# Will this change to a Trainium2 kernel pass its check?

The kernel runs 3 model parts in a row (tinystar, lstm, stablelm) on the 8 cores of one Trainium2 chip. It is written with Tile and Bass and kept as a source tree under src/, which a build step joins into one file. The check builds it, runs it in the instruction-level simulator with the race detector on, and compares the outputs with a reference. The source before the change passes.

## The change

~~~diff
--- a/src/common/norm.py
+++ b/src/common/norm.py
@@ -1,6 +1,7 @@
+from src.common import transpose
+from src.common.arena import Span
 from src.common.kit import ACT, ALU, BF16, F32
-from src.common.arena import Span
-P, STATS, AGGR = 128, 6, 2
+P, STATS = 128, 6
 def spans(prefix, width, first, last):
     return [
         Span(f"{prefix}_stats", [P, 8, STATS], F32, first, last),
@@ -18,12 +19,15 @@
     nc.gpsimd.tensor_tensor(out=mom[:, 2:3], in0=mom[:, 1:2], in1=k.consts.minus_half[:], op=ALU.pow)
     nc.vector.tensor_scalar(out=unit[:], in0=x, scalar1=mom[:, 0:1], scalar2=mom[:, 2:3], op0=ALU.subtract, op1=ALU.mult)
     return unit
-def gain_bias(k, out, ps, gain, bias, n, source=lambda i: i):
-    nc = k.nc
-    for i in range(n):
-        s = source(i)
+def turned(k, prefix, unit, out, gain, bias, blocks, spread=False):
+    nc, halves = k.nc, [k.arena.bank(f"{prefix}_norm", [P, blocks // 2, P], BF16, nth=n) for n in range(2)]
+    for i in range(blocks):
+        transpose.block(k, halves[i % 2][:, i // 2, :], unit, i, blocks if spread else 1)
+    for i in range(out.shape[1]):
+        src, g, b = halves[i % 2][:, i % blocks // 2, :], gain[:, i : i + 1], bias[:, i : i + 1]
         if i % 2:
-            nc.scalar.activation(out=out[:, i, :], in_=ps[:, s * P : (s + 1) * P], func=ACT.Identity, scale=gain[:, i : i + 1], bias=bias[:, i : i + 1])
-            continue
-        k.mark = nc.vector.tensor_scalar(out=out[:, i, :], in0=ps[:, s * P : (s + 1) * P], scalar1=gain[:, i : i + 1], scalar2=bias[:, i : i + 1], op0=ALU.mult, op1=ALU.add)
+            nc.scalar.activation(out=out[:, i, :], in_=src, func=ACT.Identity, scale=g, bias=b)
+        else:
+            nc.vector.tensor_scalar(out=out[:, i, :], in0=src, scalar1=g, scalar2=b, op0=ALU.mult, op1=ALU.add)
+    return out
 
--- a/src/common/transpose.py
+++ b/src/common/transpose.py
@@ -1,8 +1,8 @@
 P = 128
+def block(k, out, src, i, step=1):
+    view = src[:].rearrange("p (f n) -> p n f", n=step)[:, i, :] if step > 1 else src[:, i * P : (i + 1) * P]
+    k.nc.tensor.transpose(out, view, k.consts.ident[:])
 def blocks(k, out, src, n):
     for i in range(n):
-        k.nc.tensor.transpose(out[:, i * P : (i + 1) * P], src[:, i * P : (i + 1) * P], k.consts.ident[:])
-def spread_blocks(k, out, src, n):
-    for i in range(n):
-        k.nc.tensor.transpose(out[:, i * P : (i + 1) * P], src[:].rearrange("p (f n) -> p n f", n=n)[:, i, :], k.consts.ident[:])
+        block(k, out[:, i * P : (i + 1) * P], src, i)
 
--- a/src/schedule.py
+++ b/src/schedule.py
@@ -29,7 +29,10 @@
     with k.exchange.session({f"kv{i}": k.arena.tile(f"t_kv_all{i}")[:] for i in range(LAYERS)}):
         for layer in range(LAYERS):
             hT = t_qkv.normed(k, layer, 0, x_in if layer == 0 else None)
-            every = t_qkv.keys_values(k, layer, hT)
+            with by_hand(k, "PE"):
+                every = t_qkv.keys_values(k, layer, hT)
+                qz, out = t_qkv.queries(k, layer, hT)
+                warm.products(k, WARM_EXCHANGE, 1)
             if layer == 0:
                 t_load.mask(k)
                 t_load.blanks(k)
@@ -43,8 +46,6 @@
                 l_load.input_weight(k)
             else:
                 l_load.weights(k)
-            qz, out = t_qkv.queries(k, layer, hT)
-            warm.products(k, WARM_EXCHANGE, 1, out)
             keys, values = t_qkv.spread(k, every)
             mixT = attend.attend(k, qz, keys, values)
             out = t_project.attention_out(k, layer, mixT)
--- a/src/stablelm/plan.py
+++ b/src/stablelm/plan.py
@@ -3,7 +3,7 @@
 from src.common.kit import BF16, CORES, F32
 from src.stablelm.config import CHUNK, CHUNKS, HALF, HEAD, HI, K, LO, LOADS, OWN, OWN_WIDTH, P, PAST, ROT, SCORES, SEQS, TURNS
 PARAM_ROWS = 2 * K
-BANKS = {"s_params": (6,), "s_norm": (6,), "s_qkv": (4,), "s_qT": (6,), "s_scores": (7,), "s_soft": (4,), "s_pT": (7,), "s_new": (6,), "s_values": (4,), "s_out": (4,)}
+BANKS = {"s_params": (6,), "s_norm": (6, 7), "s_qkv": (4,), "s_qT": (6,), "s_scores": (7,), "s_soft": (4,), "s_pT": (7,), "s_new": (6,), "s_values": (4,), "s_out": (4,)}
 def spans():
     out = norm.spans("s", HALF, "l2", "l2") + params.spans("s", PARAM_ROWS, "hand", "hand", "l2")
     out += [
--- a/src/stablelm/qkv.py
+++ b/src/stablelm/qkv.py
@@ -1,15 +1,10 @@
-from src.common import norm, transpose
-from src.common.kit import BF16
+from src.common import norm
 from src.stablelm.config import EPS, HALF, K, KHALF, OWN_WIDTH, P
 CUTS = ((0, 512), (512, 3 * OWN_WIDTH))
 def normed(k):
-    a = k.arena
+    a, p = k.arena, k.params["s"]
     unit = norm.centre(k, "s", a.tile("s_x")[:].rearrange("p c f -> p (c f)"), HALF, EPS, 512)
-    ps = a.bank("s_norm", [P, HALF], BF16)
-    transpose.blocks(k, ps, unit, KHALF)
-    hT, p = a.tile("s_hT"), k.params["s"]
-    norm.gain_bias(k, hT, ps, p.col("g_a"), p.col("b_a"), K, lambda i: i % KHALF)
-    return hT
+    return norm.turned(k, "s", unit, a.tile("s_hT"), p.col("g_a"), p.col("b_a"), KHALF)
 def start(k):
     ps, bias = k.arena.bank("s_qkv", [P, 3 * OWN_WIDTH]), k.arena.tile("s_b_qkv")
     for lo, hi in CUTS:
--- a/src/tinystar/load.py
+++ b/src/tinystar/load.py
@@ -15,7 +15,8 @@
     x_in = a.tile("t_x_in")
     view = k.ins["tinystar_x"].rearrange("(i c j) d -> i c j d", i=BLOCKS, c=CORES)
     for i in range(BLOCKS):
-        nc.scalar.dma_start(out=x_in[RUN * i : RUN * (i + 1), :], in_=view[i, bass.ds(k.pid_act, 1), :, :].rearrange("c j d -> (c j) d"))
+        queue, pid = (nc.sync, k.pid) if i % 2 else (nc.scalar, k.pid_act)
+        queue.dma_start(out=x_in[RUN * i : RUN * (i + 1), :], in_=view[i, bass.ds(pid, 1), :, :].rearrange("c j d -> (c j) d"))
     nc.gpsimd.tensor_copy(a.tile("t_x")[:], x_in[:])
     return x_in
 def vectors(k):
--- a/src/tinystar/plan.py
+++ b/src/tinystar/plan.py
@@ -7,8 +7,8 @@
 FIRST, LAST, END = "t0.norm", "t1.down", "hand"
 PARAM_ROWS = LAYERS * KW + LAYERS * KH + LAYERS
 BANKS = {
-    "t_params": (7,), "t_norm": (7, 5), "t_q": (0,), "t_kv": (2,), "t_vT": (3,), "t_scores": tuple(range(6)), "t_small": (6, 7),
-    "t_out": (0,), "t_up": (0, 1, 2, 3), "t_rows": (6,), "t_y0": (5,), "warm": (4, 6, 7),
+    "t_params": (7,), "t_norm": (5, 4), "t_q": (0,), "t_kv": (2,), "t_vT": (3,), "t_scores": tuple(range(6)), "t_small": (6, 7),
+    "t_out": (0,), "t_up": (0, 1, 2, 3), "t_rows": (6,), "t_y0": (5,), "warm": (3, 6, 7),
 }
 def spans():
     a, z = "setup", LAST
--- a/src/tinystar/qkv.py
+++ b/src/tinystar/qkv.py
@@ -1,14 +1,10 @@
-from src.common import norm, transpose
+from src.common import norm
 from src.common.kit import ALU, BF16, F32
 from src.tinystar.config import BLOCKS, CHUNKS, EPS, HEAD, KW, NORM_CHUNK, P, RUN, WIDTH
 def normed(k, layer, which, x=None):
-    a = k.arena
+    a, cols = k.arena, k.arena.tile("t_norms")
     unit = norm.centre(k, "t", (x or a.tile("t_x"))[:], WIDTH, EPS, NORM_CHUNK)
-    ps = a.bank("t_norm", [P, WIDTH], BF16, nth=which)
-    transpose.spread_blocks(k, ps, unit, KW)
-    hT, cols = a.fresh("t_hT"), a.tile("t_norms")
-    norm.gain_bias(k, hT, ps, cols[:, 2 * which, layer], cols[:, 2 * which + 1, layer], KW)
-    return hT
+    return norm.turned(k, "t", unit, a.fresh("t_hT"), cols[:, 2 * which, layer], cols[:, 2 * which + 1, layer], KW, spread=True)
 def keys_values(k, layer, hT):
     nc, a = k.nc, k.arena
     w = k.stream.take(f"kv{layer}")
~~~

## Review

The diff moves the keys, the queries and the warm products into a by_hand block for PE and drops out from warm.products and k.mark from norm.py. Where are by_hand, warm.products, k.mark, WARM_EXCHANGE, gain_bias and spread_blocks defined and used in src/?

~~~text
$ grep -rnE 'by_hand|warm\.|def products|\.mark\b|WARM_|gain_bias|spread_blocks|norm\.(spans|AGGR)|AGGR' src
src/tinystar/plan.py:15:    out = norm.spans("t", WIDTH, FIRST, z) + params.spans("t", PARAM_ROWS, a, "t0.norm", z)
src/tinystar/attend.py:2:from src.common.order import by_hand
src/tinystar/attend.py:25:    with by_hand(k, "PE", "DVE", "ACT", "POOL"):
src/tinystar/qkv.py:8:    transpose.spread_blocks(k, ps, unit, KW)
src/tinystar/qkv.py:10:    norm.gain_bias(k, hT, ps, cols[:, 2 * which, layer], cols[:, 2 * which + 1, layer], KW)
src/schedule.py:4:from src.common.order import by_hand
src/schedule.py:15:    return consts.spans("setup", "end") + warm.spans("setup", "l2") + stream.spans("setup", RING_LAST) + t_plan.spans() + l_plan.spans() + s_plan.spans()
src/schedule.py:17:WARM_NORM, WARM_EXCHANGE = 12, 12
src/schedule.py:47:            warm.products(k, WARM_EXCHANGE, 1, out)
src/schedule.py:51:            warm.products(k, WARM_NORM, 0, out)
src/schedule.py:53:            ffn.mlp(k, layer, hT, WARM_NORM if layer + 1 < LAYERS else 0)
src/schedule.py:62:    with k.exchange.session(slots), by_hand(k, "PE", "DVE", "ACT", "POOL"):
src/schedule.py:64:        warm.products(k, WARM_EXCHANGE, 2)
src/schedule.py:85:                warm.products(k, WARM_EXCHANGE, 2)
src/schedule.py:116:            warm.products(k, WARM_EXCHANGE, 2)
src/schedule.py:159:    warm.clear(k)
src/common/transpose.py:5:def spread_blocks(k, out, src, n):
src/common/norm.py:3:P, STATS, AGGR = 128, 6, 2
src/common/norm.py:21:def gain_bias(k, out, ps, gain, bias, n, source=lambda i: i):
src/common/norm.py:28:        k.mark = nc.vector.tensor_scalar(out=out[:, i, :], in0=ps[:, s * P : (s + 1) * P], scalar1=gain[:, i : i + 1], scalar2=bias[:, i : i + 1], op0=ALU.mult, op1=ALU.add)
src/common/warm.py:8:def products(k, count, place, behind=None):
src/common/order.py:3:def by_hand(k, *names):
src/stablelm/score.py:30:    def products(chunk):
src/stablelm/plan.py:8:    out = norm.spans("s", HALF, "l2", "l2") + params.spans("s", PARAM_ROWS, "hand", "hand", "l2")
src/stablelm/value.py:27:    def products(chunk):
src/stablelm/qkv.py:11:    norm.gain_bias(k, hT, ps, p.col("g_a"), p.col("b_a"), K, lambda i: i % KHALF)
src/stablelm/qkv.py:18:def products(k, ps, hT, blocks):
~~~

The grep listed the uses: by_hand is defined at src/common/order.py:3, warm.products at src/common/warm.py:8 and k.mark is set at norm.py:28 with no reader in the list. How does schedule.py order the session, the keys, the queries and the loads around the hunk of the diff?

~~~text
$ cat -n src/schedule.py | sed -n '1,75p'
1	from src.common import consts, stream, warm
2	from src.common.arena import Arena
3	from src.common.exchange import Exchange
4	from src.common.order import by_hand
5	from src.common.stream import Stream
6	from src.lstm import load as l_load, plan as l_plan, project as l_project, start as l_start, step as l_step
7	from src.lstm.config import PAIR, PARTS, STEPS
8	from src.stablelm import inputs as s_inputs, load as s_load, plan as s_plan, project as s_project, qkv as s_qkv, rope, score, soft, value
9	from src.stablelm.config import CHUNKS, HELD, K as K_BLOCKS, LOADS, SCORES, TURNS, VALUES
10	from src.tinystar import attend, ffn, finish, load as t_load, plan as t_plan, project as t_project, qkv as t_qkv
11	from src.tinystar.config import LAYERS, P, RUN
12	STAGES = ["setup"] + [f"t{i}.{s}" for i in range(LAYERS) for s in ("norm", "qkv", "attend", "proj", "up", "down")]
13	STAGES += ["hand"] + [f"l{s}" for s in range(STEPS)] + ["end"]
14	def all_spans():
15	    return consts.spans("setup", "end") + warm.spans("setup", "l2") + stream.spans("setup", RING_LAST) + t_plan.spans() + l_plan.spans() + s_plan.spans()
16	RING_LAST = {i: "t1.proj" for i in range(2, 6)} | {i: "t1.up" for i in range(6, 12)} | {i: "t1.down" for i in (0, 1, 12, 13, 14, 15)}
17	WARM_NORM, WARM_EXCHANGE = 12, 12
18	def flat(tile, lead):
19	    names = " ".join("abc"[: len(tile.shape) - lead])
20	    return tile[:].rearrange(f"p r {names} -> p r ({names})") if len(tile.shape) > 3 else tile[:]
21	def tinystar(k, ahead):
22	    x_in = t_load.tokens(k)
23	    t_load.norms(k)
24	    t_load.weights(k, 0, "kv")
25	    k.stream.hold(x_in[P - RUN :])
26	    t_load.weights(k, 0, "q")
27	    t_load.weights(k, 0, "o")
28	    t_load.vectors(k)
29	    with k.exchange.session({f"kv{i}": k.arena.tile(f"t_kv_all{i}")[:] for i in range(LAYERS)}):
30	        for layer in range(LAYERS):
31	            hT = t_qkv.normed(k, layer, 0, x_in if layer == 0 else None)
32	            every = t_qkv.keys_values(k, layer, hT)
33	            if layer == 0:
34	                t_load.mask(k)
35	                t_load.blanks(k)
36	            k.stream.hold(every)
37	            for part in ("o", "up", "down")[layer == 0 :]:
38	                t_load.weights(k, layer, part)
39	            if layer == 0:
40	                for part in ("kv", "q"):
41	                    t_load.weights(k, 1, part)
42	                s_load.weights(k)
43	                l_load.input_weight(k)
44	            else:
45	                l_load.weights(k)
46	            qz, out = t_qkv.queries(k, layer, hT)
47	            warm.products(k, WARM_EXCHANGE, 1, out)
48	            keys, values = t_qkv.spread(k, every)
49	            mixT = attend.attend(k, qz, keys, values)
50	            out = t_project.attention_out(k, layer, mixT)
51	            warm.products(k, WARM_NORM, 0, out)
52	            hT = t_qkv.normed(k, layer, 1)
53	            ffn.mlp(k, layer, hT, WARM_NORM if layer + 1 < LAYERS else 0)
54	            if layer == 1:
55	                ahead.loads("down", None)
56	    return finish.rounded(k)
57	def lstm(k, y0, y0T, between):
58	    slots = {n: flat(k.arena.tile(f"l_xT{n[1]}"), 2) for n in ("x1", "x2")}
59	    slots |= {f"state{s}": k.arena.tile(f"l_state{s}")[:] for s in range(1, STEPS + 1)}
60	    slots |= {"x3": k.arena.tile("s_x")[:], "mixT": flat(k.arena.tile("s_mixT_all"), 2)}
61	    slots |= {"y0": finish.buffer(k), "y2": s_project.buffer(k)} | {f"y1{n}": l_project.buffer(k, n) for n in range(len(PARTS))}
62	    with k.exchange.session(slots), by_hand(k, "PE", "DVE", "ACT", "POOL"):
63	        l_start.inputs(k, y0T)
64	        warm.products(k, WARM_EXCHANGE, 2)
65	        twice = l_start.state(k)
66	        l_start.own_block(k)
67	        between.turns("hand")
68	        states, banks = [k.arena.tile("l_state0")[:]], l_step.input_parts(k, 0)
69	        for s in range(STEPS):
70	            if s == 2:
71	                l_project.step_rows(k, 1, states[2])
72	                s_inputs.gather(k)
73	            l_step.state_part(k, s, banks, states[s])
74	            mine, twice = l_step.cell(k, s, banks, twice)
75	            states.append(l_step.spread(k, s, mine))
~~~

The grep listed src/tinystar/qkv.py as a user of the gain_bias function that the diff removes, and the diff puts its keys_values and queries into by_hand. Which PE, DVE and DMA instructions do keys_values, queries and spread issue, and on which tiles and banks?

~~~text
$ cat -n src/tinystar/qkv.py | sed -n '1,70p'
1	from src.common import norm, transpose
2	from src.common.kit import ALU, BF16, F32
3	from src.tinystar.config import BLOCKS, CHUNKS, EPS, HEAD, KW, NORM_CHUNK, P, RUN, WIDTH
4	def normed(k, layer, which, x=None):
5	    a = k.arena
6	    unit = norm.centre(k, "t", (x or a.tile("t_x"))[:], WIDTH, EPS, NORM_CHUNK)
7	    ps = a.bank("t_norm", [P, WIDTH], BF16, nth=which)
8	    transpose.spread_blocks(k, ps, unit, KW)
9	    hT, cols = a.fresh("t_hT"), a.tile("t_norms")
10	    norm.gain_bias(k, hT, ps, cols[:, 2 * which, layer], cols[:, 2 * which + 1, layer], KW)
11	    return hT
12	def keys_values(k, layer, hT):
13	    nc, a = k.nc, k.arena
14	    w = k.stream.take(f"kv{layer}")
15	    ps = a.bank("t_kv", [P, P])
16	    for i in range(KW):
17	        for n in range(2):
18	            nc.tensor.matmul(ps[n * HEAD : (n + 1) * HEAD, :], lhsT=w[:, n, i, :], rhs=hT[:, i, :], start=i == 0, stop=i == KW - 1)
19	    mine = a.fresh("t_kv")
20	    nc.vector.tensor_scalar(out=mine[:], in0=ps[:], scalar1=k.params["t"].col("b_kv", layer, 1), scalar2=None, op0=ALU.add)
21	    return k.exchange.gather(f"kv{layer}", mine[:])
22	def queries(k, layer, hT):
23	    nc, a = k.nc, k.arena
24	    w = [k.stream.take(f"q{layer}{half}") for half in range(2)]
25	    ps = a.bank("t_q", [P, KW, P])
26	    for n in range(KW):
27	        for i in range(KW):
28	            out = nc.tensor.matmul(ps[:, n, :], lhsT=w[i // 3][:, i % 3, n * P : (n + 1) * P], rhs=hT[:, i, :], start=i == 0, stop=i == KW - 1)
29	    qz, bias = a.tile("t_qz"), k.params["t"].col("b_q", layer * KW, KW)
30	    for h in range(2):
31	        rows = slice(h * HEAD, (h + 1) * HEAD)
32	        for lo, hi in ((0, 4), (4, KW)):
33	            spread = bias[rows, lo:hi].unsqueeze(2).to_broadcast([HEAD, hi - lo, P])
34	            nc.vector.tensor_tensor(out=qz[rows, lo:hi, h, :], in0=ps[rows, lo:hi, :], in1=spread, op=ALU.add)
35	    return qz, out
36	def spread(k, every):
37	    nc, a = k.nc, k.arena
38	    keys, vT, values = a.fresh("t_keys"), a.fresh("t_vT"), a.tile("t_values")
39	    order = lambda t: t.rearrange("p i c (r j) -> p i (c r) j", j=RUN)
40	    src = every.rearrange("p r (i j) -> p i r j", j=RUN)
41	    nc.vector.tensor_copy(order(keys[0:HEAD]), src[0:HEAD])
42	    nc.scalar.copy(out=order(keys[HEAD:P]), in_=src[0:HEAD])
43	    nc.gpsimd.tensor_copy(order(vT[HEAD:P]), src[HEAD:P])
44	    ps = a.bank("t_vT", [P, BLOCKS, CHUNKS, HEAD], BF16)
45	    for i in range(BLOCKS):
46	        for c in range(CHUNKS):
47	            nc.tensor.transpose(ps[:, i, c, :], vT[HEAD:P, i, c, :], k.consts.ident[HEAD:P, HEAD:P])
48	    nc.vector.tensor_copy(values[:, :, :, 0:HEAD], ps[:])
49	    return keys, values
~~~

The grep pointed to src/common/order.py:3 for by_hand, which the diff newly wraps around keys_values, queries and the warm products. What does by_hand force on the PE?

~~~text
$ cat -n src/common/order.py | sed -n '1,40p'
1	from concourse import mybir
2	ENGINES = {"PE": mybir.EngineType.PE, "DVE": mybir.EngineType.DVE, "ACT": mybir.EngineType.Activation, "POOL": mybir.EngineType.Pool, "SP": mybir.EngineType.SP}
3	def by_hand(k, *names):
4	    return k.tc.manual_schedule(engines={ENGINES[n] for n in names})
5	def behind(k, later, earlier, why):
6	    info = mybir.DependencyInfo(mybir.DependencyClass.NoSync, mybir.DependencyReason.DATA)
7	    one = lambda x: x if hasattr(x, "name") else x.ins
8	    k.tc.add_manual_dep(one(later), one(earlier).name, info, reason=why)
~~~

The grep pointed to src/common/warm.py:8 for products, whose fourth argument the diff drops in schedule.py. Which memory do the products read and write, and what does the behind argument order?

~~~text
$ cat -n src/common/warm.py | sed -n '1,40p'
1	from src.common.arena import Span
2	from src.common.kit import BF16
3	P, COLS = 128, 512
4	def spans(first, last):
5	    return [Span("zeros", [P, COLS], BF16, first, last)]
6	def clear(k):
7	    k.nc.gpsimd.memset(k.arena.tile("zeros")[:], 0.0)
8	def products(k, count, place, behind=None):
9	    zeros, ps = k.arena.tile("zeros"), k.arena.bank("warm", [P, COLS], nth=place)
10	    def issue():
11	        for _ in range(count):
12	            k.nc.tensor.matmul(ps[:], lhsT=zeros[:, 0:P], rhs=zeros[:], start=True, stop=True)
13	    if behind is None:
14	        issue()
15	    else:
16	        with k.tc.issue_after(behind.ins):
17	            issue()
~~~

With behind unset, the warm products follow at lines 13 and 14 of warm.py at bank place 1; by_hand wraps tc.manual_schedule, whose effect on waits those lines did not show. The diff puts half of the x_in loads on nc.sync, so which queue carries tokens, norms, weights and the mask in src/tinystar/load.py, and with what registers?

~~~text
$ cat -n src/tinystar/load.py | sed -n '1,60p'
1	import numpy as np
2	import concourse.bass as bass
3	from src.common.kit import ALU, BF16, CORES, F32
4	from src.common.params import Params
5	from src.tinystar import peak
6	from src.tinystar.config import BLOCKS, CHUNKS, DOWN_ROWS, HEAD, HIDDEN, KH, KW, LAYERS, MASKED, P, RUN, UP_COLS, WIDTH
7	NORMS = ("g_a", "b_a", "g_m", "b_m")
8	def norms(k):
9	    raw, cols = k.arena.tile("t_norms_in"), k.arena.tile("t_norms")
10	    for i, name in enumerate(NORMS):
11	        k.nc.sync.dma_start(out=raw[:, i], in_=k.ins[f"tinystar_{name}"].rearrange("l (p k) -> p l k", p=P))
12	    k.nc.scalar.copy(out=cols[:], in_=raw[:])
13	def tokens(k):
14	    a, nc = k.arena, k.nc
15	    x_in = a.tile("t_x_in")
16	    view = k.ins["tinystar_x"].rearrange("(i c j) d -> i c j d", i=BLOCKS, c=CORES)
17	    for i in range(BLOCKS):
18	        nc.scalar.dma_start(out=x_in[RUN * i : RUN * (i + 1), :], in_=view[i, bass.ds(k.pid_act, 1), :, :].rearrange("c j d -> (c j) d"))
19	    nc.gpsimd.tensor_copy(a.tile("t_x")[:], x_in[:])
20	    return x_in
21	def vectors(k):
22	    rows = lambda name: k.ins[f"tinystar_{name}"].rearrange("l (n p) -> (l n) p", p=P)
23	    entries = [("b_q", LAYERS * KW, [(rows("b_q"), 0, 0)]), ("b_up", LAYERS * KH, [(rows("b_up"), 0, 0)])]
24	    entries += [("b_kv", LAYERS, [(k.ins["tinystar_b_k"], 0, 0), (k.ins["tinystar_b_v"], 0, HEAD)])]
25	    k.params["t"] = Params(k, "t", entries)
26	    bias = k.arena.tile("t_bias")
27	    for i, name in enumerate(("b_o", "b_down")):
28	        src = k.ins[f"tinystar_{name}"].rearrange("l d -> (l d)").unsqueeze(0)
29	        k.nc.sync.dma_start(out=bias[:, i * LAYERS * WIDTH : (i + 1) * LAYERS * WIDTH], in_=src)
30	def mask(k):
31	    a, nc = k.arena, k.nc
32	    table = nc.inline_tensor(np.repeat(RUN * np.arange(CORES), P).reshape(CORES, P).astype(np.float32), name="core_table")
33	    nc.sync.dma_start(out=a.tile("t_core")[:], in_=table[bass.ds(k.pid, 1), :].rearrange("o p -> p o"))
34	    order = a.tile("t_order")
35	    nc.gpsimd.iota(order[:], pattern=[[P, CHUNKS], [-1, RUN]], base=0, channel_multiplier=1, allow_small_or_imprecise_dtypes=True)
36	    nc.gpsimd.tensor_scalar(out=a.tile("t_mask")[:], in0=order[:], scalar1=a.tile("t_core")[:], scalar2=MASKED, op0=ALU.is_gt, op1=ALU.mult)
37	def blanks(k):
38	    k.nc.gpsimd.memset(k.arena.tile("t_qz")[:], 0.0)
39	    k.nc.gpsimd.memset(k.arena.tile("t_values")[:], 1.0)
40	    peak.constants(k)
41	def weights(k, layer, part):
42	    w = lambda name: k.ins[f"tinystar_w_{name}"][layer]
43	    by_k = lambda ap: ap.rearrange("(k p) n -> p k n", p=P)
44	    by_p = lambda ap: ap.rearrange("(p k) n -> p k n", p=P)
45	    s = k.stream
46	    if part == "kv":
47	        s.ring(f"kv{layer}", [P, 2, KW, HEAD], (0, by_p(w("k"))), (1, by_p(w("v"))))
48	    if part in ("q", "o"):
49	        view = (by_p if part == "q" else by_k)(w(part))
50	        for half in range(2):
51	            s.ring(f"{part}{layer}{half}", [P, KW // 2, WIDTH], (None, view[:, half * KW // 2 : (half + 1) * KW // 2, :]))
52	    if part == "up":
53	        for i in range(HIDDEN // UP_COLS):
54	            s.ring(f"up{layer}{i}", [P, KW, UP_COLS], (None, by_p(w("up"))[:, :, i * UP_COLS : (i + 1) * UP_COLS]))
55	    if part == "down":
56	        for i in range(KH // DOWN_ROWS):
57	            s.ring(f"down{layer}{i}", [P, DOWN_ROWS, WIDTH], (None, by_k(w("down"))[:, i * DOWN_ROWS : (i + 1) * DOWN_ROWS, :]))
~~~

The lines of schedule.py showed k.stream.hold(x_in[P - RUN :]) at line 25 and hold(every) at line 36, and qkv.py takes from the stream, now before hold(every). What does src/common/stream.py do in hold and take, and on which queue?

~~~text
$ cat -n src/common/stream.py | sed -n '1,60p'
1	from src.common.arena import Span
2	from src.common.kit import BF16
3	from src.common.order import behind
4	SLOTS, SLOT_ELEMS = 16, 3072
5	DEPTH = 4
6	def spans(first, last):
7	    return [Span(f"ring{i}", [128, SLOT_ELEMS], BF16, first, last[i]) for i in range(SLOTS)]
8	def corner(ap):
9	    return ap[(slice(0, 1),) * len(ap.shape)]
10	class Stream:
11	    def __init__(self, k):
12	        self.k, self.live, self.gate, self.last = k, {}, None, None
13	        self.slots = self.loads = 0
14	        self.sems = [k.tc.alloc_semaphore(f"stream{i}") for i in range(DEPTH)]
15	    def hold(self, arrived):
16	        self.gate = arrived
17	    def load(self, tile, *parts):
18	        k, sem = self.k, self.sems[self.loads % DEPTH]
19	        if self.gate is not None:
20	            k.nc.gpsimd.tensor_copy(out=corner(tile[:]), in_=corner(self.gate))
21	            self.gate = None
22	        with k.tc.tile_critical(name=f"load{self.loads}", done={(sem, 16 * len(parts)): [tile[:]]}) as section:
23	            for out, src in parts:
24	                k.nc.sync.dma_start(out=out, in_=src).then_inc(sem, 16)
25	        if self.last is not None:
26	            behind(k, section, self.last, "stream order")
27	        self.last = section
28	        self.loads += 1
29	    def ring(self, name, shape, *parts):
30	        tile = self.k.arena.fresh(f"ring{self.slots % SLOTS}", shape, BF16)
31	        self.slots += 1
32	        self.load(tile, *[(tile[:] if cut is None else tile[:, cut], src) for cut, src in parts])
33	        self.live[name] = tile
34	    def take(self, name):
35	        return self.live.pop(name)
~~~

The lines of src/tinystar/qkv.py showed banks and fresh tiles taken from the arena, and the diff gives t_norm and s_norm two halves with nth. How does src/common/arena.py place banks by BANKS, nth and size, and does it release or guard a bank shared by two names?

~~~text
$ cat -n src/common/arena.py | sed -n '1,80p'
1	import random
2	import concourse.bass as bass
3	from concourse import mybir
4	SBUF_LIMIT = 192 * 1024
5	BANK_BYTES = 2048
6	ALIGN = 64
7	WIDTH = {mybir.dt.float32: 4, mybir.dt.int32: 4, mybir.dt.uint32: 4, mybir.dt.bfloat16: 2}
8	def per_partition(shape, dtype):
9	    n = WIDTH[dtype]
10	    for d in shape[1:]:
11	        n *= d
12	    return n
13	class Span:
14	    def __init__(self, name, shape, dtype, first, last, at=None):
15	        self.name, self.shape, self.dtype = name, list(shape), dtype
16	        self.first, self.last, self.at = first, last, at
17	        self.bytes = -(-per_partition(shape, dtype) // ALIGN) * ALIGN
18	def lay(order, live):
19	    done, found = [], {}
20	    for s in order:
21	        a, b = live[s.name]
22	        at = s.at or 0
23	        for lo, hi in sorted((found[o.name], found[o.name] + o.bytes) for o in done if live[o.name][0] <= b and a <= live[o.name][1]):
24	            if at + s.bytes <= lo:
25	                break
26	            assert s.at is None or hi <= at, f"{s.name} is pinned on used bytes"
27	            at = max(at, hi)
28	        found[s.name] = at
29	        done.append(s)
30	    return found, max(found[s.name] + s.bytes for s in order)
31	def place(spans, stages):
32	    index = {s: i for i, s in enumerate(stages)}
33	    live = {s.name: (index[s.first], index[s.last]) for s in spans}
34	    shake, best = random.Random(1), None
35	    for n in range(400):
36	        weight = {s.name: s.bytes * shake.uniform(1 - n / 400, 1) for s in spans}
37	        found, top = lay(sorted(spans, key=lambda s: (s.at is None, -weight[s.name], live[s.name][0])), live)
38	        best = min(best or (top, found), (top, found), key=lambda x: x[0])
39	        if best[0] <= SBUF_LIMIT:
40	            return best[1]
41	    raise AssertionError(f"the plan takes {best[0]} bytes of a partition, {SBUF_LIMIT} are there")
42	class Arena:
43	    def __init__(self, tc, ctx, spans, stages, banks):
44	        assert len({s.name for s in spans}) == len(spans), "two spans share a name"
45	        self.spans = {s.name: s for s in spans}
46	        self.offsets = place(spans, stages)
47	        self.sbuf = ctx.enter_context(tc.tile_pool(name="arena", bufs=1))
48	        self.psum = ctx.enter_context(tc.tile_pool(name="banks", bufs=1, space=bass.MemoryType.PSUM))
49	        self.made, self.count, self.banks = {}, 0, banks
50	    def tile(self, name):
51	        if name not in self.made:
52	            s = self.spans[name]
53	            self.made[name] = self.sbuf.tile(s.shape, s.dtype, name=name, tag=name, offset=self.offsets[name])
54	        return self.made[name]
55	    def fresh(self, name, shape=None, dtype=None):
56	        s = self.spans[name]
57	        self.count += 1
58	        shape, dtype = shape or s.shape, dtype or s.dtype
59	        assert per_partition(shape, dtype) <= s.bytes, f"{name}: {shape} does not fit"
60	        label = f"{name}_{self.count}"
61	        return self.sbuf.tile(list(shape), dtype, name=label, tag=label, offset=self.offsets[name])
62	    def bank(self, name, shape, dtype=mybir.dt.float32, nth=0):
63	        places = self.banks[name]
64	        number, n = places[nth % len(places)], per_partition(shape, dtype)
65	        assert number * BANK_BYTES + n <= 8 * BANK_BYTES
66	        self.count += 1
67	        label = f"{name}_{self.count}"
68	        return self.psum.tile(list(shape), dtype, name=label, tag=label, offset=number * BANK_BYTES)
~~~

The lines of schedule.py showed the exchange session at line 29 around the gather of keys_values, which the diff moves into by_hand for the PE. Which semaphores and waits does the gather in src/common/exchange.py issue?

~~~text
$ cat -n src/common/exchange.py | sed -n '1,80p'
1	from contextlib import contextmanager
2	from concourse.libnrt import CoreAddress, get_dma_mask_from_physical
3	from concourse.replica_groups import logical_to_physical_core_id
4	from src.common.kit import CORES
5	from src.common.order import ENGINES
6	ARMS = 128
7	GROUPS = [list(range(CORES))]
8	class Exchange:
9	    def __init__(self, k):
10	        self.k, self.cc, self.slots = k, None, {}
11	    @contextmanager
12	    def session(self, slots):
13	        with self.k.tc.collective(replica_groups=GROUPS, shared_outs=list(slots.values()), sems=len(slots)) as cc:
14	            self.cc, self.slots = cc, {n: (ap, sem) for (n, ap), sem in zip(slots.items(), cc.sems)}
15	            yield
16	        self.cc, self.slots = None, {}
17	    def gather(self, name, mine, pattern="R p f -> S p R f"):
18	        out, sem = self.slots[name]
19	        inc = self.cc.remote_dma_broadcast_einops(out, mine, remote_sem=sem, repeat=pattern)
20	        self.cc.wait_inc(sem, inc, acquire=[out])
21	        return out
22	    def to_first(self, name, mine, place):
23	        out, sem = self.slots[name]
24	        self.k.nc.scalar.dma_start(out=place(0), in_=mine)
25	        arrived = sum(bin(route(r, r)[1]).count("1") for r in range(1, CORES))
26	        for arm in self.k.tc.SwitchCoreId([ENGINES["POOL"]], n=ARMS):
27	            rank = arm.logical % CORES
28	            if rank:
29	                first, mask = route(arm.logical, rank)
30	                self.cc.remote_dma(place(rank), mine, remote_sem=sem, pid=first.pnc, routing_id=first.rid, dma_engine_mask=mask)
31	            else:
32	                self.cc.wait_inc(sem, arrived, acquire=[out])
33	    def on_first(self, store):
34	        with self.k.tc.issue_after(self.k.stream.last):
35	            for arm in self.k.tc.SwitchCoreId([ENGINES["SP"]], n=ARMS):
36	                if arm.logical % CORES == 0:
37	                    store()
38	def route(logical, rank):
39	    here, there = logical_to_physical_core_id(logical, 0), logical_to_physical_core_id(logical - rank, 0)
40	    return CoreAddress.from_physical(there), get_dma_mask_from_physical(here, there)
~~~

Ring loads run on nc.sync with a Pool copy as gate, and each bank is a new tile at number * 2048. Hazards named: layer 0 queries now write t_qz ahead of the whole-tile memset at load.py:38; new bank neighbours on 3, 4, 5 and 7; parity if KHALF is odd; the SP queue. Who else touches t_qz and these banks?

~~~text
$ grep -rnE 't_qz|blanks\(|qz\b|\.bank\("|^(K|KW|KHALF|P|HALF|BLOCKS|WIDTH|MASKED|[A-Z, ]*(KHALF|KW)[A-Z, ]*) ?=' src
src/tinystar/mix.py:9:    bank = a.bank("t_small", [P, 512], nth=pair)
src/tinystar/config.py:1:P = 128
src/tinystar/config.py:3:KW, KH = WIDTH // P, HIDDEN // P
src/tinystar/config.py:9:MASKED = -1e30
src/tinystar/project.py:20:    ps = k.arena.bank("t_out", [P, WIDTH])
src/tinystar/plan.py:26:        Span("t_qz", [P, KW, 2, P], BF16, a, z),
src/tinystar/finish.py:8:    ps = a.bank("t_y0", [P, WIDTH], BF16)
src/tinystar/ffn.py:14:    hidT, rows = a.fresh("t_hidT"), a.bank("t_rows", [P, WIDTH])
src/tinystar/ffn.py:16:    ps = [a.bank("t_up", [P, PER, P], nth=b) for b in range(BANKS)]
src/tinystar/attend.py:5:def scores(k, pair, qz, keys):
src/tinystar/attend.py:8:        ps = k.arena.bank("t_scores", [128, cols], nth=3 * pair + b)
src/tinystar/attend.py:12:                nc.tensor.matmul(grid.chunk(ps, i, c), lhsT=keys[:, i, c, :], rhs=qz[:, pair, :, RUN * i :], start=n == c == 0, stop=False)
src/tinystar/attend.py:22:def attend(k, qz, keys, values):
src/tinystar/attend.py:28:                banks[it] = scores(k, it, qz, keys)
src/tinystar/load.py:37:def blanks(k):
src/tinystar/load.py:38:    k.nc.gpsimd.memset(k.arena.tile("t_qz")[:], 0.0)
src/tinystar/qkv.py:7:    ps = a.bank("t_norm", [P, WIDTH], BF16, nth=which)
src/tinystar/qkv.py:15:    ps = a.bank("t_kv", [P, P])
src/tinystar/qkv.py:25:    ps = a.bank("t_q", [P, KW, P])
src/tinystar/qkv.py:29:    qz, bias = a.tile("t_qz"), k.params["t"].col("b_q", layer * KW, KW)
src/tinystar/qkv.py:34:            nc.vector.tensor_tensor(out=qz[rows, lo:hi, h, :], in0=ps[rows, lo:hi, :], in1=spread, op=ALU.add)
src/tinystar/qkv.py:35:    return qz, out
src/tinystar/qkv.py:44:    ps = a.bank("t_vT", [P, BLOCKS, CHUNKS, HEAD], BF16)
src/schedule.py:35:                t_load.blanks(k)
src/schedule.py:46:            qz, out = t_qkv.queries(k, layer, hT)
src/schedule.py:49:            mixT = attend.attend(k, qz, keys, values)
src/common/params.py:3:P = 128
src/common/transpose.py:1:P = 128
src/common/warm.py:9:    zeros, ps = k.arena.tile("zeros"), k.arena.bank("warm", [P, COLS], nth=place)
src/common/arena.py:7:WIDTH = {mybir.dt.float32: 4, mybir.dt.int32: 4, mybir.dt.uint32: 4, mybir.dt.bfloat16: 2}
src/common/consts.py:3:P = 128
src/lstm/step.py:7:        ps = a.bank("l_gates", [P, len(gates), PAIR * SEQS], nth=b)
src/lstm/config.py:1:P = 128
src/lstm/config.py:3:K = WIDTH // P
src/lstm/start.py:25:    ps = a.bank("l_start", [P, K + 2, SEQS], BF16)
src/lstm/project.py:5:    ps = a.bank("l_rows", [SEQS, P])
src/stablelm/soft.py:6:    ps, new, e, p = a.bank("s_soft", [P, OWN, PAST]), a.tile("s_new"), a.tile("s_e"), a.tile("s_p")
src/stablelm/config.py:1:P = 128
src/stablelm/config.py:3:HALF = WIDTH // 2
src/stablelm/config.py:4:K, KHALF = WIDTH // P, HALF // P
(48 lines in all)
~~~

The grep showed qz written at qkv.py:34 and t_qz zeroed at load.py:38, with blanks called at schedule.py:35; its output was cut at 40 of 48 lines, so the bank neighbours stay incomplete. attend.py:12 reads qz as the matmul's rhs. What does attend do after that with scores, mask and exponent, and would a zeroed query give finite numbers?

~~~text
$ cat -n src/tinystar/attend.py | sed -n '1,60p'
1	from src.common.kit import ACT
2	from src.common.order import by_hand
3	from src.tinystar import grid, mix, peak
4	from src.tinystar.config import CHUNKS, PAIRS, RUN, SCALE
5	def scores(k, pair, qz, keys):
6	    nc, banks = k.nc, []
7	    for b, cols in enumerate(grid.COLS):
8	        ps = k.arena.bank("t_scores", [128, cols], nth=3 * pair + b)
9	        banks.append(ps)
10	        for n, i in enumerate(grid.BLOCKS_OF[b]):
11	            for c in range(CHUNKS):
12	                nc.tensor.matmul(grid.chunk(ps, i, c), lhsT=keys[:, i, c, :], rhs=qz[:, pair, :, RUN * i :], start=n == c == 0, stop=False)
13	        mask = k.arena.tile("t_mask")[:].unsqueeze(2).to_broadcast([128, CHUNKS, 2, RUN])
14	        for i in grid.BLOCKS_OF[b]:
15	            nc.tensor.matmul(grid.both(ps, i)[:, :, :, 0:RUN], lhsT=k.consts.ident[:], rhs=mask, start=False, stop=i == grid.BLOCKS_OF[b][-1])
16	    return banks
17	def exponentials(k, pair, banks):
18	    nc, p = k.nc, k.arena.fresh(f"t_p{pair % 2}")
19	    for ps, at, cols in zip(banks, grid.START, grid.COLS):
20	        nc.scalar.activation(out=p[:, at : at + cols], in_=ps[:], func=ACT.Exp, scale=SCALE)
21	    return p
22	def attend(k, qz, keys, values):
23	    mixT = k.arena.fresh("t_mixT")
24	    banks, tops, p, rows = {}, {}, {}, {}
25	    with by_hand(k, "PE", "DVE", "ACT", "POOL"):
26	        for it in range(PAIRS + 3):
27	            if it < PAIRS:
28	                banks[it] = scores(k, it, qz, keys)
29	                tops[it] = peak.over_keys(k, it, banks[it])
30	            if 0 <= it - 1 < PAIRS:
31	                peak.subtract(k, banks[it - 1], tops.pop(it - 1))
32	                p[it - 1] = exponentials(k, it - 1, banks.pop(it - 1))
33	            if 0 <= it - 2 < PAIRS:
34	                rows[it - 2] = mix.mix(k, it - 2, p.pop(it - 2), values)
35	            if 0 <= it - 3 < PAIRS:
36	                mix.turn(k, it - 3, rows.pop(it - 3), mixT)
37	    return mixT
~~~

attend.py:12, 15 and 20 showed scores of keys times qz plus a mask, then an Exp with SCALE, with the maximum taken by peak between; zeros give finite sums there, though peak was not opened. The open point is the order at t_qz: do docs/ say that Tile orders overlapping writes, across engines and tiles, by issue order?

~~~text
$ grep -rnE 'program order|issue order|WAW|write.after.write|overlap' docs
(library or docs, not printed)
~~~

That grep answered in part: the Tile page (docs/trainium-docs/programming-models/02-tile.md, lines 48 and 245) says at line 245 that dependencies between reads and writes are tracked by a tile's access history, and at line 48 that the first write to a tile placed by hand is held until the tiles written before it on those bytes are no longer used. Issue order is likely its rule, though the page was not read in full. Bank neighbours, the KHALF parity and the SP queue stay open. Does the check show wrong values?

## Verdict

1. The change issues queries at line 34 of the changed schedule.py, ahead of t_load.mask and t_load.blanks (lines 37-38 there, 34-35 before), splits the transposed blocks of normed over two banks, moves place 0 of warm from bank 4 to bank 3 and puts odd x_in loads on nc.sync.
2. Before, layer 0 ran blanks first: load.py:38 zeroes the whole of t_qz on Pool, then qkv.py:34 writes one half of the rows for each h on DVE. The other halves stay zero.
3. Now qkv.py:34 is issued first and the memset second, on the same tile. Tile tracks write after write from the access history (02-tile.md:245), so the memset likely waits for the DVE writes and then erases them. That is ordered, so it is no race.
4. attend.py:12 then reads qz as rhs: zero in layer 0. The scores at attend.py:12-15 are the mask alone, so attention is likely uniform over the allowed keys; the numbers likely stay finite. Layer 1 skips blanks and writes its own queries, but its input is already wrong.
5. take at stream.py:35 only pops a tile, and q0 and q1 are loaded before their use (schedule.py:26, 41), so the earlier take does not fail.
6. Open: bank neighbours on 3, 4, 5 and 7, the parity of KHALF, and the x_in loads on nc.sync next to the gated stream. They weigh less than step 3.

Forecast: wrong values.

## The check

~~~text
tile_stack_tinystar_lstm_stablelm.py: 40 modules, 1295 lines
Relative error of output 0 in the simulator: 3.765e-01
Relative error of output 1 in the simulator: 3.091e-01
Relative error of output 2 in the simulator: 3.863e-01
E   AssertionError: relative error 3.764519e-01 > 2e-2 in output 0
E   assert 0.37645186249121626 < 0.02
1 failed
~~~

## Finding the cause

The check showed relative errors of 3.765e-01, 3.091e-01 and 3.863e-01 in outputs 0 to 2, so the run ended with finite wrong values. The diff's hunk in schedule.py now stands in src/. Where exactly do blanks and queries stand, and what lines would a patch have to move?

~~~text
$ cat -n src/schedule.py | sed -n '28,60p'
28	    t_load.vectors(k)
29	    with k.exchange.session({f"kv{i}": k.arena.tile(f"t_kv_all{i}")[:] for i in range(LAYERS)}):
30	        for layer in range(LAYERS):
31	            hT = t_qkv.normed(k, layer, 0, x_in if layer == 0 else None)
32	            with by_hand(k, "PE"):
33	                every = t_qkv.keys_values(k, layer, hT)
34	                qz, out = t_qkv.queries(k, layer, hT)
35	                warm.products(k, WARM_EXCHANGE, 1)
36	            if layer == 0:
37	                t_load.mask(k)
38	                t_load.blanks(k)
39	            k.stream.hold(every)
40	            for part in ("o", "up", "down")[layer == 0 :]:
41	                t_load.weights(k, layer, part)
42	            if layer == 0:
43	                for part in ("kv", "q"):
44	                    t_load.weights(k, 1, part)
45	                s_load.weights(k)
46	                l_load.input_weight(k)
47	            else:
48	                l_load.weights(k)
49	            keys, values = t_qkv.spread(k, every)
50	            mixT = attend.attend(k, qz, keys, values)
51	            out = t_project.attention_out(k, layer, mixT)
52	            warm.products(k, WARM_NORM, 0, out)
53	            hT = t_qkv.normed(k, layer, 1)
54	            ffn.mlp(k, layer, hT, WARM_NORM if layer + 1 < LAYERS else 0)
55	            if layer == 1:
56	                ahead.loads("down", None)
57	    return finish.rounded(k)
58	def lstm(k, y0, y0T, between):
59	    slots = {n: flat(k.arena.tile(f"l_xT{n[1]}"), 2) for n in ("x1", "x2")}
60	    slots |= {f"state{s}": k.arena.tile(f"l_state{s}")[:] for s in range(1, STEPS + 1)}
~~~

Blanks stand at line 38, behind queries at line 34, so the memset of load.py:39 is issued second on t_qz. blanks also calls peak.constants at load.py:41. Which tiles and engines does peak.constants in src/tinystar/peak.py use, so that an earlier call would be harmless?

~~~text
$ grep -rnE . src/tinystar/peak.py
1:from src.common.arena import Span
2:from src.common.kit import ALU, AX, BF16
3:from src.tinystar import grid
4:from src.tinystar.config import BLOCKS, CHUNKS, MASKED, P, RUN
5:RUNS = 2 * BLOCKS
6:SLOTS = BLOCKS * CHUNKS
7:def spans(first, last):
8:    out = [Span("t_minus", [P, P], BF16, "setup", last)]
9:    for i in range(2):
10:        out += [
11:            Span(f"t_slots{i}", [P, SLOTS, RUNS], BF16, "setup", last),
12:            Span(f"t_top{i}", [P, RUNS], BF16, first, last),
13:            Span(f"t_fold{i}", [P, RUNS], BF16, first, last),
14:            Span(f"t_spread{i}", [P, RUNS, RUN], BF16, "setup", last),
15:        ]
16:    return out
17:def constants(k):
18:    k.nc.vector.memset(k.arena.tile("t_minus")[:], -1.0)
19:    for i in range(2):
20:        k.nc.gpsimd.memset(k.arena.tile(f"t_slots{i}")[:], MASKED)
21:        k.nc.gpsimd.memset(k.arena.tile(f"t_spread{i}")[:], 0.0)
22:def over_keys(k, pair, banks):
23:    nc, a, n = k.nc, k.arena, pair % 2
24:    slots, spread, (top, fold) = a.tile(f"t_slots{n}"), a.tile(f"t_spread{n}"), (a.fresh(f"t_{x}{n}") for x in ("top", "fold"))
25:    for b, ps in enumerate(banks):
26:        for i in grid.BLOCKS_OF[b]:
27:            out = slots[:, CHUNKS * i : CHUNKS * (i + 1), :].rearrange("p c (h t) -> p c h t", h=2)[:, :, :, i:]
28:            nc.vector.tensor_reduce(out=out, in_=grid.both(ps, i).rearrange("p c h (t x) -> p c h t x", x=RUN), axis=AX.X, op=ALU.max, apply_transpose=True)
29:    nc.vector.tensor_reduce(out=top[:], in_=slots[:].rearrange("p s r -> p r s"), axis=AX.X, op=ALU.max)
30:    for half in (64, 32):
31:        src = top if half == 64 else fold
32:        nc.vector.tensor_tensor(out=fold[0:half, :], in0=src[0:half, :], in1=src[half : 2 * half, :], op=ALU.max)
33:    ident = k.consts.ident[0:RUN, 0:RUN].unsqueeze(1).to_broadcast([RUN, RUNS, RUN])
34:    nc.vector.tensor_tensor(out=spread[0:RUN], in0=fold[0:RUN, :].unsqueeze(2).to_broadcast([RUN, RUNS, RUN]), in1=ident, op=ALU.mult)
35:    return spread
36:def subtract(k, banks, spread):
37:    cols = spread[:].rearrange("r (h b) x -> r h (b x)", h=2)
38:    for b, ps in enumerate(banks):
39:        for i in grid.BLOCKS_OF[b]:
40:            rhs = cols[:, :, RUN * i :].unsqueeze(1).to_broadcast([P, CHUNKS, 2, grid.tokens(i)])
(41 lines in all)
~~~

peak.constants writes t_minus, t_slots and t_spread on DVE and Pool, and their spans start at "setup" in peak.py. The remaining tile of blanks is t_values, from load.py:40. From which stage do the spans of t_values and t_qz in src/tinystar/plan.py hold their bytes, so that an earlier memset hits no other live tile?

~~~text
$ cat -n src/tinystar/plan.py | sed -n '1,50p'
1	from src.common import norm, params
2	from src.common.arena import Span
3	from src.common.kit import BF16, CORES, F32
4	from src.tinystar import grid, peak
5	from src.tinystar.config import BLOCKS, CHUNKS, KH, KW, LAYERS, P, RUN, WIDTH
6	from src.tinystar.mix import SUMMED
7	FIRST, LAST, END = "t0.norm", "t1.down", "hand"
8	PARAM_ROWS = LAYERS * KW + LAYERS * KH + LAYERS
9	BANKS = {
10	    "t_params": (7,), "t_norm": (5, 4), "t_q": (0,), "t_kv": (2,), "t_vT": (3,), "t_scores": tuple(range(6)), "t_small": (6, 7),
11	    "t_out": (0,), "t_up": (0, 1, 2, 3), "t_rows": (6,), "t_y0": (5,), "warm": (3, 6, 7),
12	}
13	def spans():
14	    a, z = "setup", LAST
15	    out = norm.spans("t", WIDTH, FIRST, z) + params.spans("t", PARAM_ROWS, a, "t0.norm", z)
16	    out += [
17	        Span("t_x_in", [P, WIDTH], BF16, a, "t0.norm"),
18	        Span("t_x", [P, WIDTH], F32, a, END),
19	        Span("t_core", [P, 1], F32, a, a),
20	        Span("t_order", [P, CHUNKS, RUN], F32, a, a),
21	        Span("t_mask", [P, CHUNKS, RUN], BF16, a, z),
22	        Span("t_norms_in", [P, 4, LAYERS, KW], BF16, a, "t0.norm"),
23	        Span("t_norms", [P, 4, LAYERS, KW], F32, a, z),
24	        Span("t_bias", [1, 2 * LAYERS * WIDTH], BF16, a, z),
25	        Span("t_hT", [P, KW, P], BF16, FIRST, z),
26	        Span("t_qz", [P, KW, 2, P], BF16, a, z),
27	        Span("t_kv", [P, P], BF16, FIRST, z),
28	        Span("t_keys", [P, BLOCKS, CHUNKS, P], BF16, FIRST, z),
29	        Span("t_vT", [P, BLOCKS, CHUNKS, P], BF16, FIRST, z),
30	        Span("t_values", [P, BLOCKS, CHUNKS, SUMMED], BF16, a, z),
31	        Span("t_mixT", [P, KW, P], BF16, FIRST, z),
32	        Span("t_hidT", [P, KH, P], BF16, FIRST, z),
33	        Span("t_y0", [P, WIDTH], BF16, END, "l7"),
34	        Span("t_y0T", [P, BLOCKS, KW, RUN], BF16, END, END),
35	    ]
36	    out += [Span(f"t_kv_all{i}", [P, CORES, P], BF16, a, f"t{i}.attend") for i in range(LAYERS)]
37	    for i in range(2):
38	        out += [Span(f"t_p{i}", [P, grid.TOTAL], BF16, FIRST, z), Span(f"t_recip{i}", [P, 2], F32, FIRST, z), Span(f"t_mix{i}", [P, P], BF16, FIRST, z)]
39	    out += peak.spans(FIRST, z)
40	    return out
~~~

The spans of t_qz and t_values run from "setup" to "t1.down" at plan.py:14, 26 and 30, so an earlier memset takes no bytes of another span live in those stages; mask stays where it is. Does the check pass with blanks issued behind vectors, ahead of the queries?

The check names a relative error of 3.765e-01 in output 0 against 2e-2, with no race and no bad read. The diff moved t_qkv.queries from behind the loads to schedule.py:34, while t_load.blanks stayed at line 38. In layer 0 the DVE additions of queries (qkv.py:34 before the change) now fill t_qz first. Then load.py:39 sets the whole tile to 0.0 on Pool, and Tile likely makes that memset wait for the earlier writes. attend.py:12 reads t_qz as rhs, so the queries of layer 0 are zero and its scores hold the mask alone. The wrong y of layer 0 passes on into the later outputs. The line that set it off is the queries call moved ahead of blanks.

~~~diff
--- a/src/schedule.py
+++ b/src/schedule.py
@@ -26,6 +26,7 @@
     t_load.weights(k, 0, "q")
     t_load.weights(k, 0, "o")
     t_load.vectors(k)
+    t_load.blanks(k)
     with k.exchange.session({f"kv{i}": k.arena.tile(f"t_kv_all{i}")[:] for i in range(LAYERS)}):
         for layer in range(LAYERS):
             hT = t_qkv.normed(k, layer, 0, x_in if layer == 0 else None)
@@ -35,7 +36,6 @@
                 warm.products(k, WARM_EXCHANGE, 1)
             if layer == 0:
                 t_load.mask(k)
-                t_load.blanks(k)
             k.stream.hold(every)
             for part in ("o", "up", "down")[layer == 0 :]:
                 t_load.weights(k, layer, part)
~~~

The memset of t_qz comes first and queries fill it afterwards, so layer 0 attends with real queries. The check likely passes, with all three outputs under 2e-2. The other moves of the change, the banks, the warm products and the x_in loads on nc.sync, stay as they are.

~~~text
tile_stack_tinystar_lstm_stablelm.py: 40 modules, 1295 lines
Relative error of output 0 in the simulator: 4.514e-03
Relative error of output 1 in the simulator: 4.790e-03
Relative error of output 2 in the simulator: 5.901e-03
1 passed
~~~

The fix was run again with one part left out at a time (lines of the changed kernel):
- src/schedule.py:29: needed; without it: E   AssertionError: Releasing unallocated Tile BassTileRelease(name='I-4813', opcode='TileRelease', engine=EngineType.SP, debug=OpDebugInfo(op_name=None, tensorizer_id=None, filename='
- src/schedule.py:38: needed; without it: E   AssertionError: relative error 3.764519e-01 > 2e-2 in output 0

## Why

In the changed src/schedule.py, layer 0 calls t_qkv.queries at line 34 and t_load.blanks at line 38. queries writes t_qz on nc.vector; blanks then sets the whole of t_qz to 0.0 on nc.gpsimd, and attend.py:12 reads it as rhs. Output 0 was off by 3.765e-01. With blanks moved behind t_load.vectors, the check passed at 4.514e-03; with that early call kept and the late one restored, the error was 3.764519e-01 again. The runs moved blanks as a whole, so they do not isolate the t_qz memset. The code points to it: t_values, t_slots and t_spread are used in spread and attend, after blanks in both orders.

In these runs the check passed where blanks was called only before queries wrote t_qz, and gave wrong values where it was called after.

Read before the verdict: src/schedule.py:1-75, src/tinystar/qkv.py:1-70, src/common/order.py:1-40, src/common/warm.py:1-40, src/tinystar/load.py:1-60, src/common/stream.py:1-60, src/common/arena.py:1-80, src/common/exchange.py:1-80, src/tinystar/attend.py:1-60.
